# Will this change to a Trainium2 kernel pass its check?

The kernel runs 3 model parts in a row (pe, gru, lumina) on the 8 cores of one Trainium2 chip. It is written with Tile and Bass and kept as a source tree under src/, which a build step joins into one file. The check builds it, runs it in the instruction-level simulator with the race detector on, and compares the outputs with a reference. The source before the change passes.

## The change

~~~diff
--- a/src/common/arena.py
+++ b/src/common/arena.py
@@ -12,8 +12,6 @@
         self.used = used
     def __getitem__(self, name):
         self.used.add(name)
-        return super().__getitem__(name)
-    def read(self, name):
         return super().__getitem__(name)
 class Arena:
     def __init__(self, nc):
--- a/src/gru/load.py
+++ b/src/gru/load.py
@@ -26,5 +26,5 @@
         k["gb_ol"].append(stream.load(sp, t["gb_ol"][32 * g : 32 * g + 32, :], ins["gru_b_o"][at : at + c.OUT_W].partition_broadcast(32)))
     return k
 def last_rows(nc, t, stream):
-    return [stream.load(nc.sync, t["gxl"][32 * g : 32 * g + 32, :], t.read("y_g")[64:96, c.OUT_W * (g % 2) : c.OUT_W * (g % 2) + c.OUT_W]) for g in range(4)]
+    return [stream.load(nc.sync, t["gxl"][32 * g : 32 * g + 32, :], t["y_g"][64:96, c.OUT_W * (g % 2) : c.OUT_W * (g % 2) + c.OUT_W]) for g in range(4)]
 
--- a/src/gru/out.py
+++ b/src/gru/out.py
@@ -25,7 +25,8 @@
     v = nc.vector
     for ticket in tk["gb_o"] + tk["gb_ol"] + tk["gxl"]:
         stream.need(v, ticket)
-    s.rs.up(v.tensor_tensor(out=t["gyp"][:, :], in0=t.read("y_g")[0:64, 0:768], in1=t["gb_o"][:, :], op=ALU.add))
+    s.y0.wait(v, 1)
+    s.rs.up(v.tensor_tensor(out=t["gyp"][:, :], in0=t["y_g"][0:64, 0:768], in1=t["gb_o"][:, :], op=ALU.add))
     s.rs.up(v.tensor_tensor(out=t["gxl"][:, :], in0=t["gxl"][:, :], in1=t["gb_ol"][:, :], op=ALU.add))
 def add_early(nc, a, t, s):
     s.rs.wait(nc.vector, 1)
--- a/src/gru/section.py
+++ b/src/gru/section.py
@@ -8,19 +8,21 @@
 FREES = (5, 11, 17, 19)
 def section(tc, a, t, k, ins, stream, tk, every):
     nc = tc.nc
-    s = Sems(tc, "g", own="ho fin", pe="pb pt pr pz pn pe pl dn fm ht bt", act="r z n hl da kp", dve="dv h t1 t2 zh om on hm yp yl fy y st fi fo hr rs",
+    s = Sems(tc, "g", own="ho fin", pe="pb pt pr pz pn pe pl dn fm ht bt yr", act="r z n hl da kp y0", dve="y1 dv h t1 t2 zh om on hm yp yl fy y st fi fo hr rs",
              pool="rv rp")
     done = {}
     a.used.clear()
     with tc.tile_critical(name="gru", done=done):
-        tk["gxl"] = load.last_rows(nc, t, stream)
         e = iter(range(mlp.M))
         for b in range(3):
             drive.all_rows(nc, a, t, s, stream, tk, b)
         drive.first_state(nc, a, t, k, s, stream, tk)
         for b in range(3, 6):
             drive.all_rows(nc, a, t, s, stream, tk, b)
-        down_e(nc, a, t, s, e, 5)
+        s.da.wait(nc.tensor, 2)
+        s.dv.wait(nc.tensor, 3)
+        mlp.turn_back(nc, a, t, k, s)
+        down_e(nc, a, t, s, e, 3)
         for gate in (0, 2, 1):
             drive.share(nc, a, t, s, stream, tk, 0, gate)
         for step in range(c.STEPS):
@@ -39,18 +41,10 @@
             recur.turn_state(nc, a, t, k, s, step, "on")
             down_e(nc, a, t, s, e, 2 if step + 1 < c.STEPS else 0)
         out.last(nc, a, t, s)
-        tk |= {"lw_o": [], "lw_gu": []}
-        for part in range(3):
-            s.dn.wait(nc.sync, part + 1)
-            tk["lw_o"] += l_load.w_o(nc, t, ins, stream, part)
-            if part < 2:
-                s.hm.wait(nc.sync, 2 * part + 3)
-                tk["lw_gu"].append(l_load.gate_up(nc, t, ins, stream, part))
-        s.dn.wait(nc.sync, 4)
-        tk |= l_load.rows(nc, t, every, stream)
         recur.store_rest(nc, a, t, s, 0)
         for b in (1, 3, 5):
             drive.store_all(nc, a, t, s, b)
+        mlp.store_rows(nc, a, t, s, 0)
         for step in range(c.STEPS):
             if step:
                 recur.keep(nc, t, s, step)
@@ -62,6 +56,19 @@
         recur.store_main(nc, a, t, s, 0)
         for b in (0, 2, 4):
             drive.store_all(nc, a, t, s, b)
+        mlp.store_rows(nc, a, t, s, 1)
+        s.y0.wait(nc.sync, 1)
+        s.y1.wait(nc.sync, 1)
+        tk["gxl"] = load.last_rows(nc, t, stream)
+        tk |= {"lw_o": [], "lw_gu": []}
+        for part in range(3):
+            s.dn.wait(nc.sync, part + 1)
+            tk["lw_o"] += l_load.w_o(nc, t, ins, stream, part)
+            if part < 2:
+                s.hm.wait(nc.sync, 2 * part + 3)
+                tk["lw_gu"].append(l_load.gate_up(nc, t, ins, stream, part))
+        s.dn.wait(nc.sync, 4)
+        tk |= l_load.rows(nc, t, every, stream)
         for step in range(c.STEPS):
             recur.products(nc, a, t, s, step)
             recur.store_main(nc, a, t, s, step + 1)
--- a/src/pe/front.py
+++ b/src/pe/front.py
@@ -7,19 +7,19 @@
 def names(op, *numbers):
     return " ".join(f"{op}{n}" for n in numbers)
 LAST = attention.PER * len(attention.BLOCKS)
-PE = """H14 T0 H8 T1 H5 c0 H3 T2 B K0 c1 T3 Q0 c2 T4 x0 V0 c3 T5 c4 T6 K1 c5 T7 T8 y0 K2 T9 x1 V1 k0 q0
+PE = """H6 A H8 T0 H8 T1 H5 c0 H3 T2 B K0 c1 T3 Q0 c2 T4 x0 V0 c3 T5 c4 T6 K1 c5 T7 T8 y0 K2 T9 x1 V1 k0 q0
         K3 x2 V2a x3 V2b k1 k2 s0 Q1a V3a s1 s2 w0 Q1b k3 s3 w1 V3b y1 q1 s4 w2 V4 w3 s5 w4 s6 w5 Q2a s7 s8 w6 Q2b
         s9 w7 y2 s10 w8 q2 s11 w9
         """ + " ".join(f"s{n + 2} w{n}" for n in range(10, LAST - 2)) + f" w{LAST - 2} w{LAST - 1}"
 ACT = "T0 T1 c0 W T2 B K0 c1 T3 Q0 c2 T4 V0 c3 T5 c4 T6 K1 c5 T7 T8 K2 T9 V1 K3 V2 e0 e1 e2 Q1 e3 V3 e4 V4 e5 e6 e7 Q2 " + names("e", *range(8, LAST))
-DVE = """S0 G0 N0 S1 G1 S2 N1 G2 A W N2 S3 G3 S4 N3 G4 S5 x0 N4 G5 S6 X0 N5 G6 S7 N6 G7 S8 N7 G8 S9 N8 G9 y0 x1 N9
+DVE = """S0 G0 A N0 S1 G1 S2 N1 G2 W N2 S3 G3 S4 N3 G4 S5 x0 N4 G5 S6 X0 N5 G6 S7 N6 G7 S8 N7 G8 S9 N8 G9 y0 x1 N9
          Y0 X1 x2 k0 x3 X2 q0 X3 Z0 k1 k2 k3 y1 q1 Y1 Z1 d0 y2 Y2 Z2 q2 d1 d2 d3 d4"""
 POOL = "R0 R1 D0 R2 D1 R3 D2 R4 D3 R5 D4 R6 D5 R7 R8 R9"
 TURNS = Turns(pe=PE, act=ACT, dve=DVE)
 UNIT = {"K": 0, "Q": 1, "k": 0, "q": 1, "x": 0, "y": 1, "X": 0, "Y": 1}
 def section(tc, a, t, k, ins, stream):
     nc, tk = tc.nc, {}
-    s = Sems(tc, "pf", own="ws fg fin", pe="bm tr ct pj rt nr pv st2 po fl qt", act="be ht cs qb vv ex ln qs",
+    s = Sems(tc, "pf", own="ws fg fin", pe="gt bm tr ct pj rt nr pv st2 po fl qt", act="be ht cs qb vv ex ln qs",
              dve="vec st ag hr t1 qc ro sq nk kb bd cl fm rc nd", pool="ve rs cd bz")
     def pe(order):
         for op, i, part in steps(order):
@@ -30,6 +30,8 @@
                 ln_a.transpose(nc, a, t, k, s, i)
             elif op == "B":
                 ln_a.biases(nc, a, t, s, stream, tk)
+            elif op == "A":
+                ln_a.turn_vectors(nc, a, t, s, stream, tk)
             elif op == "H":
                 warm(nc, a, t, i, 7)
             elif op in "xy":
@@ -70,7 +72,7 @@
             elif op == "N":
                 ln_a.normalize(nc, t, s, i)
             elif op == "A":
-                ln_a.gain(nc, t, s, stream, tk)
+                ln_a.gain(nc, a, t, s)
             elif op == "W":
                 ln_a.scale_weights(nc, t, s, stream, tk, nc.vector, range(4, 8))
             elif op in "xy":
@@ -95,11 +97,11 @@
     with tc.tile_critical(name="pe_front", done=done):
         tk.update(l_load.cond(nc, t, ins, stream))
         tk.update(load.first(nc, t, ins, stream))
-        load.tables(nc, t, ins, stream, tk, nc.gpsimd, 0)
+        for j in range(2):
+            load.tables(nc, t, ins, stream, tk, nc.gpsimd, j)
         pe("H6 M")
         mod.silu(nc, a, t, s)
         nc.scalar.preload_act_table_set("natural_log_exp_and_others")
-        load.tables(nc, t, ins, stream, tk, nc.scalar, 1)
         tk.update(load.second(nc, t, s, ins, stream, tk))
         tk.update(l_load.modulation(nc, t, ins, stream))
         s.bz.up(nc.gpsimd.memset(t["bvrow"][:, :], 0.0))
--- a/src/pe/ln_a.py
+++ b/src/pe/ln_a.py
@@ -3,14 +3,22 @@
 from src.pe import config as c
 AF = mybir.ActivationFunctionType
 ALU = mybir.AluOpType
-def gain(nc, t, s, stream, tk):
-    stream.need(nc.vector, tk["gb"][0])
-    s.vec.up(nc.vector.tensor_copy(t["gain"][:, :], t["gb_a"][:, 0, :]))
+def turn_vectors(nc, a, t, s, stream, tk):
+    for j, ticket in enumerate(tk["gb"]):
+        stream.need(nc.tensor, ticket)
+        for ch in range(c.K):
+            last = nc.tensor.matmul(a.bank(5, 1, at=8 * j + ch), lhsT=t["gb_row"][:, j, ch :: c.K], rhs=t["ones"][0:1, 0:1], start=True, stop=True, skip_group_check=True)
+    s.gt.up(last)
+def gain(nc, a, t, s):
+    s.gt.wait(nc.vector, 1)
+    nc.vector.tensor_copy(t["gain"][:, :], a.bank(5, 8))
+    s.vec.up(nc.vector.tensor_copy(t["gb_a"][:, :], a.bank(5, 8, at=8)))
 def biases(nc, a, t, s, stream, tk):
     pe = nc.tensor
-    for ticket in [tk["gb"][1]] + tk["w"] + tk["b"]:
+    for ticket in tk["w"] + tk["b"]:
         stream.need(pe, ticket)
-    b_a, one = t["gb_a"][:, 1, :], t["ones"][0:1, 0:1]
+    s.vec.wait(pe, 1)
+    b_a, one = t["gb_a"], t["ones"][0:1, 0:1]
     for m in range(2):
         for ch in range(c.K):
             pe.matmul(a.bank(6, 1, at=m), lhsT=t["wraw"][:, m, ch, :], rhs=b_a[:, ch : ch + 1], start=ch == 0, stop=False)
--- a/src/pe/load.py
+++ b/src/pe/load.py
@@ -11,7 +11,7 @@
         k["x", i] = stream.load(sp, t["x"][:, i, :], x[:, i, :])
         for m, name in weights.get(i, ()):
             k["w"].append(stream.load(sp, t["wraw"][:, m, :, :], ins[name].rearrange("(p j) n -> p j n", j=8)))
-    k["gb"] = [stream.load(act, t["gb_a"][:, j, :], ins[name].rearrange("(p j) -> p j", j=8)) for j, name in enumerate(("pe_g_a", "pe_b_a"))]
+    k["gb"] = [stream.load(act, t["gb_row"][:, j, :], ins[name][:].partition_broadcast(1)) for j, name in enumerate(("pe_g_a", "pe_b_a"))]
     k["b"] = [stream.load(act, t["braw"][:, j, :], ins[name][:].partition_broadcast(1)) for j, name in enumerate(("pe_b_q", "pe_b_k", "pe_b_v"))]
     return k
 def own_rows(nc, t, ins):
--- a/src/pe/mlp.py
+++ b/src/pe/mlp.py
@@ -35,16 +35,20 @@
     s.dn.wait(nc.vector, i + 1)
     s.xm.wait(nc.vector, 2)
     s.yt.up(nc.vector.scalar_tensor_tensor(t["gxT"][:, ch, :], g_part(a, i), t["vec"][:, 48 + ch : 49 + ch], t["xT"][:, ch, :], ALU.mult, ALU.add))
-def turn_back(nc, a, t, k, s, which):
-    s.ge.wait(nc.tensor, M)
-    for i in which:
-        ch = CHUNKS[i]
-        s.yt.wait(nc.tensor, i + 1)
-        last = nc.tensor.transpose(a.bank_bf(4, 128, rows=slice(0, 96), at=128 * ch), t["gxT"][:, ch, :], k.ident)
-    s.yr.up(last)
-def store_rows(nc, a, t, s):
-    s.yr.wait(nc.scalar, s.yr.count())
-    s.y.up(nc.scalar.copy(t["y_g"][:, :], a.bank_bf(4, 1024, rows=slice(0, 96))))
+ROW_BANKS = (5, 7)
+def turn_back(nc, a, t, k, s):
+    for ch in range(8):
+        last = nc.tensor.transpose(a.bank_bf(ROW_BANKS[ch // 4], 128, rows=slice(0, 96), at=128 * (ch % 4)), t["gxT"][:, ch, :], k.ident)
+        if ch % 4 == 3:
+            s.yr.up(last)
+def store_rows(nc, a, t, s, half):
+    eng = nc.vector if half else nc.scalar
+    s.yr.wait(eng, half + 1)
+    out, ps = t["y_g"][:, 512 * half : 512 * half + 512], a.bank_bf(ROW_BANKS[half], 512, rows=slice(0, 96))
+    if half:
+        s.y1.up(eng.tensor_copy(out, ps))
+    else:
+        s.y0.up(eng.copy(out, ps))
 def down_e(nc, a, t, i):
     for n in range(2):
         last = nc.tensor.matmul(a.bank(6, rows=slice(64 * n, 64 * n + 64)), lhsT=t["hid"][:, i, 96:160], rhs=t["w_down"][:, i, 512 * n : 512 * n + 512], start=i == 0, stop=False, skip_group_check=True)
--- a/src/pe/mlp_section.py
+++ b/src/pe/mlp_section.py
@@ -6,7 +6,7 @@
 from src.pe import ln_m, mlp
 def section(tc, a, t, k, ins, stream, tk, every):
     nc = tc.nc
-    s = Sems(tc, "pm", own="ge yt y fin", pe="mt gt lt lp up dn yr", pool="ld", dve="mc lf lw lc se gm xm lq ls lb lf2")
+    s = Sems(tc, "pm", own="ge yt fin", pe="mt gt lt lp up dn", pool="ld", dve="mc lf lw lc se gm xm lq ls lb lf2")
     done = {}
     a.used.clear()
     with tc.tile_critical(name="pe_mlp", done=done):
@@ -31,10 +31,8 @@
         s.lc.wait(nc.tensor, 1)
         for i in range(8):
             mlp.down_g(nc, a, t, s, stream, tk, i)
-        mlp.turn_back(nc, a, t, k, s, range(8))
         for m in range(mlp.M):
             mlp.gelu(nc, a, t, s, m)
-        mlp.store_rows(nc, a, t, s)
         tables.duplicate(nc, t, s, stream, tk)
         s.gm.up(nc.vector.memset(t["gh0"][:, :], 0.0))
         ln_m.residual(nc, a, t, s)
@@ -47,5 +45,5 @@
         for i in range(8):
             fold.projections(nc, t, s, stream, tk, range(3 * i, 3 * i + 3) if i < 2 else range(i + 4, i + 5))
             mlp.finish_g(nc, a, t, s, i)
-        close(nc, a, s, done, "dve act pe pool", [(s.ge, ["hid"]), (s.yt, ["gxT", 0, 1]), (s.y, ["y_g", 2])], [every])
+        close(nc, a, s, done, "dve act pe pool", [(s.ge, ["hid", 2]), (s.yt, ["gxT", 0, 1])], [every])
 
--- a/src/pe/out.py
+++ b/src/pe/out.py
@@ -2,14 +2,11 @@
 from src.pe import config as c
 def buffers(nc):
     return nc.dram_tensor("y0_g", [c.ROWS - c.FIRST, c.D], BF), nc.dram_tensor("y0_e", [c.FIRST, c.D], BF)
-def sends_g(t, buf):
-    place = lambda rank: buf[:, :].rearrange("(t r i) f -> r t i f", t=6, r=8)[rank]
-    return [(place, t["y_g"][:, :])]
-def sends_e(t, buf):
-    place = lambda rank: buf[:, :].rearrange("(r m) (n f) -> r n m f", r=8, n=2)[rank]
-    return [(place, t["y_e"][:, :])]
-def store_g(nc, bufs, out, here):
-    return nc.sync.dma_start(out=out[c.FIRST :, :], in_=bufs[0][:, :], cond=here)
-def store_e(nc, bufs, out, here):
-    return nc.sync.dma_start(out=out[0 : c.FIRST, :], in_=bufs[1][:, :], cond=here)
+def sends(t, bufs):
+    g = lambda rank: bufs[0][:, :].rearrange("(t r i) f -> r t i f", t=6, r=8)[rank]
+    e = lambda rank: bufs[1][:, :].rearrange("(r m) (n f) -> r n m f", r=8, n=2)[rank]
+    return [(g, t["y_g"][:, :]), (e, t["y_e"][:, :])]
+def store(nc, bufs, out, here):
+    return (nc.sync.dma_start(out=out[c.FIRST :, :], in_=bufs[0][:, :], cond=here),
+            nc.sync.dma_start(out=out[0 : c.FIRST, :], in_=bufs[1][:, :], cond=here))
 
--- a/src/pe/plan.py
+++ b/src/pe/plan.py
@@ -16,7 +16,8 @@
     "vec": ("D", 3136, (128, 64), F32),
     "lbd": ("D", 3776, (128, 8), F32),
     "gain": ("D", 3328, (128, 8), F32),
-    "gb_a": ("D", 3424, (128, 2, 8), BF),
+    "gb_a": ("D", 3424, (128, 8), BF),
+    "gb_row": ("D", 55296, (1, 2, 1024), BF),
     "mv": ("D", 3456, (128, 16, 2), F32),
     "rs": ("D", 3584, (128, 16), F32),
     "beff": ("D", 3648, (128, 4), F32),
--- a/src/schedule.py
+++ b/src/schedule.py
@@ -44,23 +44,22 @@
     mlp_section.section(tc, a, t, k, ins, stream, tk, every)
     tc.no_sync_barrier()
     y0, y1 = pe_out.buffers(nc), gru_out.buffer(nc)
-    to_first(tc, pe_out.sends_g(t, y0[0]), [y0[0][:, :]], "y0")
-    tc.no_sync_barrier()
     def before_norm():
         tc.no_sync_barrier()
         gru_section.section(tc, a, t, k, ins, stream, tk, every)
     arrived = exchange.gather(tc, t["hn_all"][:, :, :, :], t["hn_own"][:, :, :], "R p q i -> S p R q i", hold=True, body=before_norm)
-    order.behind(tc, pe_out.store_g(nc, y0, outs[0], pid == 0), arrived, "as below")
     tc.no_sync_barrier()
-    to_first(tc, pe_out.sends_e(t, y0[1]) + gru_out.sends(t, y1), [y0[1][:, :], y1[:, :]], "y1")
+    to_first(tc, pe_out.sends(t, y0), [x[:, :] for x in y0], "y0")
     flag = l_true_max.load_flag(nc, t)
     def before_heads():
         sections.attend(tc, a, t, k, ins, stream, tk)
         l_true_max.again(tc, a, t, k, flag)
     exchange.scatter(tc, [(t["lrecv"][:, :, :, :], t["lsend"][:, :, :, :])], "R p S n i -> S p R n i", before_heads)
+    to_first(tc, gru_out.sends(t, y1), [y1[:, :]], "y1")
+    tc.no_sync_barrier()
     sections.project(tc, a, t, k, ins, stream, tk)
     arrived = exchange.gather(tc, t["lh2_all"][:, :, :, :], t["lh2_own"][:, :, :], "R p q i -> S p R q i")
-    for store in (pe_out.store_e(nc, y0, outs[0], pid == 0), nc.sync.dma_start(out=outs[1][:, :], in_=y1[:, :], cond=pid == 0)):
+    for store in (*pe_out.store(nc, y0, outs[0], pid == 0), nc.sync.dma_start(out=outs[1][:, :], in_=y1[:, :], cond=pid == 0)):
         order.behind(tc, store, arrived, "output stores run beside the layers' work, not beside the exchanges")
     sums = lambda u, body: exchange.scatter(tc, [(t[f"lpr{u}"][:, :], t[f"lps{u}"][:, :])], "R (S i) f -> S (R i) f", body)
     here = pid == 0, pid_act == 0
~~~

## Review

The diff adds the tile gb_row at offset 55296 of region D, shrinks gb_a, and moves the write of y_g into the gru section. Which tiles of src/pe/plan.py lie at or around 55296, and where are y_g and ones placed?

~~~text
$ cat -n src/pe/plan.py | sed -n '1,80p'
1	from src.common.arena import BF, F32, I32
2	PLAN = {
3	    "x": ("A", 0, (128, 10, 1024), BF),
4	    "hT": ("A", 20480, (128, 8, 1280), BF),
5	    "wraw": ("A", 40960, (128, 3, 8, 128), BF),
6	    "wqkv": ("A", 47104, (128, 3, 8, 128), BF),
7	    "hrow0": ("A", 53248, (128, 1024), BF),
8	    "hrow1": ("A", 55296, (128, 1024), BF),
9	    "hrow2": ("D", 30720, (128, 1024), BF),
10	    "qk0": ("A", 57344, (128, 2, 1280), BF),
11	    "csrow": ("A", 62464, (128, 2, 10, 32), BF),
12	    "w_down": ("A", 0, (128, 32, 1024), BF),
13	    "w_up0": ("B", 0, (128, 8, 2048), BF),
14	    "w_up1": ("B", 32768, (128, 8, 2048), BF),
15	    "w_o": ("C", 0, (128, 8, 1024), BF),
16	    "vec": ("D", 3136, (128, 64), F32),
17	    "lbd": ("D", 3776, (128, 8), F32),
18	    "gain": ("D", 3328, (128, 8), F32),
19	    "gb_a": ("D", 3424, (128, 2, 8), BF),
20	    "mv": ("D", 3456, (128, 16, 2), F32),
21	    "rs": ("D", 3584, (128, 16), F32),
22	    "beff": ("D", 3648, (128, 4), F32),
23	    "raw": ("D", 3680, (128, 2, 12), F32),
24	    "ksm": ("D", 3360, (128, 16), F32),
25	    "fm": ("D", 3808, (128, 8), F32),
26	    "flag": ("D", 3840, (1, 1), I32),
27	    "fmx": ("D", 2912, (128, 2, 3), F32),
28	    "cosT": ("D", 4096, (128, 1280), BF),
29	    "sinT": ("D", 6656, (128, 1280), BF),
30	    "Q": ("D", 9216, (128, 1280), BF),
31	    "K": ("D", 11776, (128, 1280), BF),
32	    "csdup": ("D", 19456, (128, 2, 10, 128), BF),
33	    "V": ("D", 14336, (128, 10, 192), BF),
34	    "bvrow": ("D", 18176, (128, 128), BF),
35	    "braw": ("D", 28672, (1, 3, 128), BF),
36	    "sq0": ("D", 25600, (128, 512), BF),
37	    "sq1": ("D", 26624, (128, 512), BF),
38	    "rope_tmp": ("D", 32768, (128, 2, 512), BF),
39	    "PT": ("D", 19456, (128, 3, 1024), BF),
40	    "nmx": ("D", 27648, (128, 10, 2), BF),
41	    "nmT": ("D", 28160, (128, 256), BF),
42	    "rc": ("D", 30720, (128, 2, 256), F32),
43	    "cl": ("D", 61440, (128, 2, 256), F32),
44	    "send": ("D", 34816, (128, 8, 160), BF),
45	    "recv": ("D", 37376, (128, 8, 160), BF),
46	    "xo_g": ("D", 39936, (96, 1024), BF),
47	    "xo_e": ("D", 41984, (128, 512), BF),
48	    "ls_a": ("D", 43008, (128, 1024), BF),
49	    "b_down": ("D", 46848, (1, 1024), BF),
50	    "b_o": ("D", 49152, (1, 1024), BF),
51	    "ls_m": ("D", 53248, (1, 1024), BF),
52	    "xb_g": ("D", 55296, (96, 1024), F32),
53	    "xb_e": ("D", 59392, (128, 512), F32),
54	    "h2T": ("D", 61440, (128, 8, 160), BF),
55	    "ones": ("D", 64000, (128, 128), BF),
56	    "vrow": ("D", 64256, (64, 128), BF),
57	    "hid": ("D", 4096, (128, 32, 160), BF),
58	    "lb_o": ("D", 19456, (1, 1024), BF),
59	    "xT": ("D", 19456, (128, 8, 96), F32),
60	    "tmp_e": ("D", 16640, (128, 512), F32),
61	    "h2_g": ("D", 25600, (96, 1024), BF),
62	    "h2_e": ("D", 27648, (128, 512), BF),
63	    "y_g": ("D", 28672, (96, 1024), BF),
64	    "y_e": ("D", 30720, (128, 512), BF),
65	}
~~~

gb_row takes 4096 bytes from D 55296 to 59392 on partition 0, exactly the range of xb_g (1024 F32). Hazard one: a load into xb_g before the turn_vectors products read gb_row. From src/pe/load.py: is xb_g loaded there, and on which queues do gb and the tables go?

~~~text
$ cat -n src/pe/load.py | sed -n '1,60p'
1	from concourse import bass
2	from src.common import rope
3	from src.pe import config as c
4	VECS = (("pe_g_m", 0, 8), ("pe_b_m", 8, 8), ("pe_b_up", 16, 32), ("pe_ls_m", 48, 8), ("pe_b_down", 56, 8))
5	def first(nc, t, ins, stream):
6	    k = {"w": [], "cs": []}
7	    sp, act = nc.sync, nc.scalar
8	    x = ins["pe_x"].rearrange("(n p) d -> p n d", p=128)
9	    weights = {2: ((1, "pe_w_k"), (0, "pe_w_q")), 3: ((2, "pe_w_v"),)}
10	    for i in range(c.TILES):
11	        k["x", i] = stream.load(sp, t["x"][:, i, :], x[:, i, :])
12	        for m, name in weights.get(i, ()):
13	            k["w"].append(stream.load(sp, t["wraw"][:, m, :, :], ins[name].rearrange("(p j) n -> p j n", j=8)))
14	    k["gb"] = [stream.load(act, t["gb_a"][:, j, :], ins[name].rearrange("(p j) -> p j", j=8)) for j, name in enumerate(("pe_g_a", "pe_b_a"))]
15	    k["b"] = [stream.load(act, t["braw"][:, j, :], ins[name][:].partition_broadcast(1)) for j, name in enumerate(("pe_b_q", "pe_b_k", "pe_b_v"))]
16	    return k
17	def own_rows(nc, t, ins):
18	    pid = nc.gpsimd.partition_id()
19	    g = ins["pe_x"][c.FIRST :, :].rearrange("(t s) d -> t s d", t=c.STEPS)
20	    for s in range(c.STEPS):
21	        nc.gpsimd.dma_start(out=t["xo_g"][16 * s : 16 * s + 16, :], in_=g[s, bass.ds(pid * 16, 16), :])
22	    for n in range(2):
23	        nc.gpsimd.dma_start(out=t["xo_e"][64 * n : 64 * n + 64, :], in_=ins["pe_x"][bass.ds(pid * 64, 64), 512 * n : 512 * n + 512])
24	def tables(nc, t, ins, stream, tk, queue, j):
25	    tk["cs"] += rope.load(stream, queue, ins[("pe_cos", "pe_sin")[j]], t["csrow"], j, ((0, 4), (512, 4), (1024, 2)))
26	def second(nc, t, s, ins, stream, tk):
27	    k = {}
28	    for ticket in tk["w"] + tk["cs"] + tk["gb"] + tk["b"]:
29	        stream.need(nc.sync, ticket)
30	    k["vec"] = [stream.load(nc.sync, t["vrow"][row : row + n, :], ins[name].rearrange("(c p) -> c p", p=128)) for name, row, n in VECS]
31	    k["ls_a"] = stream.load(nc.sync, t["ls_a"][:, :], ins["pe_ls_a"][:].partition_broadcast(128))
32	    w_o, w_up = (ins[n].rearrange("(c p) n -> p c n", p=128) for n in ("pe_w_o", "pe_w_up"))
33	    k["w_o"] = [stream.load(nc.sync, t["w_o"][:, 4 * m : 4 * m + 4, :], w_o[:, 4 * m : 4 * m + 4, :]) for m in range(2)]
34	    for half in range(2):
35	        k["w_up", half] = [stream.load(nc.sync, t[f"w_up{half}"][:, 2 * m : 2 * m + 2, :], w_up[:, 2 * m : 2 * m + 2, 2048 * half : 2048 * half + 2048]) for m in range(4)]
36	    k["row"] = {x: stream.load(nc.sync, t[x][:, :], ins[f"pe_{x}"][:].partition_broadcast(1)) for x in ("b_o", "ls_m", "b_down")}
37	    s.hr.wait(nc.sync, c.TILES)
38	    return k
39	def down(nc, t, ins, stream, parts):
40	    w = ins["pe_w_down"].rearrange("(c p) n -> p c n", p=128)
41	    return [stream.load(nc.sync, t["w_down"][:, 4 * m : 4 * m + 4, :], w[:, 4 * m : 4 * m + 4, :]) for m in parts]
~~~

load.py shows gb and b on nc.scalar, and second making nc.sync need w, cs, gb and b before vec; xb_g is not loaded there. Both tables of line 25 now go through nc.gpsimd. Hazard two: stream tickets and their ring of semaphores may depend on queue or order. How does stream.load, called in these lines, number and wait?

~~~text
$ cat -n src/common/stream.py | sed -n '1,60p'
1	DEPTH = 12
2	class Stream:
3	    def __init__(self, tc):
4	        self.tc = tc
5	        self.rings = {}
6	        self.seen = {}
7	    def load(self, queue, out, in_):
8	        key = str(queue.engine)
9	        if key not in self.rings:
10	            self.rings[key] = [0, [self.tc.alloc_semaphore(f"load_{key.split('.')[-1]}_{i}") for i in range(DEPTH)]]
11	        ring = self.rings[key]
12	        turn, sem = ring[0] // DEPTH, ring[1][ring[0] % DEPTH]
13	        if turn:
14	            queue.wait_ge(sem, 16 * turn)
15	        queue.dma_start(out=out, in_=in_).then_inc(sem, 16)
16	        ring[0] += 1
17	        return sem, 16 * (turn + 1)
18	    def need(self, engine, ticket):
19	        sem, value = ticket
20	        key = (str(engine.engine), sem.num)
21	        if value > self.seen.get(key, 0):
22	            engine.wait_ge(sem, value)
23	            self.seen[key] = value
~~~

Independent of the stream lines, hazard one stays open: gb_row and xb_g, both on D 55296 to 59392, need to be apart in time. Which lines of src write or read xb_g, y_g, gxT, gxl or gyp, and who sets ones?

~~~text
$ grep -rnE '"(xb_g|y_g|gxT|gxl|gyp|ones|gb_a|gb_row)"' src
src/pe/proj.py:23:            last = pe.matmul(place(a, own, n), lhsT=t["ones"][0:1, 0:96], rhs=t["lb_o"][:, cols], start=False, stop=False, skip_group_check=True)
src/pe/proj.py:26:                pe.matmul(a.bank(2, rows=slice(64 * f, 64 * f + 64)), lhsT=t["ones"][0:1, 0:64], rhs=t["lb_o"][:, 512 * f : 512 * f + 512], start=False, stop=False, skip_group_check=True)
src/pe/mlp.py:37:    s.yt.up(nc.vector.scalar_tensor_tensor(t["gxT"][:, ch, :], g_part(a, i), t["vec"][:, 48 + ch : 49 + ch], t["xT"][:, ch, :], ALU.mult, ALU.add))
src/pe/mlp.py:43:        last = nc.tensor.transpose(a.bank_bf(4, 128, rows=slice(0, 96), at=128 * ch), t["gxT"][:, ch, :], k.ident)
src/pe/mlp.py:47:    s.y.up(nc.scalar.copy(t["y_g"][:, :], a.bank_bf(4, 1024, rows=slice(0, 96))))
src/pe/mlp.py:57:            last = nc.tensor.matmul(a.bank(bank, rows=slice(64 * n, 64 * n + 64)), lhsT=t["ones"][0:1, 0:64], rhs=t[x][:, 512 * n : 512 * n + 512], start=bank == 1, stop=True, skip_group_check=True)
src/pe/attention_true_max.py:38:                nc.tensor.matmul(a.bank(pair + h, Q, at=Q * kt), lhsT=t["ones"][row, :], rhs=t["nmT"][row, :], start=False, stop=True)
src/pe/plan.py:19:    "gb_a": ("D", 3424, (128, 2, 8), BF),
src/pe/plan.py:52:    "xb_g": ("D", 55296, (96, 1024), F32),
src/pe/plan.py:55:    "ones": ("D", 64000, (128, 128), BF),
src/pe/plan.py:63:    "y_g": ("D", 28672, (96, 1024), BF),
src/pe/ln_m.py:85:        x = t["xb_g"][:, 512 * half + 128 * ch : 512 * half + 128 * ch + 128]
src/pe/ln_a.py:8:    s.vec.up(nc.vector.tensor_copy(t["gain"][:, :], t["gb_a"][:, 0, :]))
src/pe/ln_a.py:13:    b_a, one = t["gb_a"][:, 1, :], t["ones"][0:1, 0:1]
src/pe/mlp_section.py:50:        close(nc, a, s, done, "dve act pe pool", [(s.ge, ["hid"]), (s.yt, ["gxT", 0, 1]), (s.y, ["y_g", 2])], [every])
src/pe/load.py:14:    k["gb"] = [stream.load(act, t["gb_a"][:, j, :], ins[name].rearrange("(p j) -> p j", j=8)) for j, name in enumerate(("pe_g_a", "pe_b_a"))]
src/pe/qkv.py:116:        last = nc.tensor.matmul(ps, lhsT=t["ones"][:, :], rhs=t["bvrow"][:, :], start=False, stop=True)
src/pe/out.py:7:    return [(place, t["y_g"][:, :])]
src/gru/drive.py:21:        last = pe.matmul(out, lhsT=t["gxT"][:, q, :], rhs=t["w_in"][:, q, at : at + BLOCK], start=q == 0, stop=q == c.K - 1)
src/gru/section.py:16:        tk["gxl"] = load.last_rows(nc, t, stream)
src/gru/plan.py:8:    "gxT": ("D", 38656, (128, 8, 96), BF),
src/gru/plan.py:24:    "gyp": ("D", 61440, (64, 768), BF),
src/gru/plan.py:25:    "gxl": ("D", 62976, (128, 384), BF),
src/gru/load.py:29:    return [stream.load(nc.sync, t["gxl"][32 * g : 32 * g + 32, :], t.read("y_g")[64:96, c.OUT_W * (g % 2) : c.OUT_W * (g % 2) + c.OUT_W]) for g in range(4)]
src/gru/out.py:26:    for ticket in tk["gb_o"] + tk["gb_ol"] + tk["gxl"]:
src/gru/out.py:28:    s.rs.up(v.tensor_tensor(out=t["gyp"][:, :], in0=t.read("y_g")[0:64, 0:768], in1=t["gb_o"][:, :], op=ALU.add))
src/gru/out.py:29:    s.rs.up(v.tensor_tensor(out=t["gxl"][:, :], in0=t["gxl"][:, :], in1=t["gb_ol"][:, :], op=ALU.add))
src/gru/out.py:34:        s.yp.up(nc.vector.tensor_tensor(out=t["gyp"][:, at : at + w], in0=a.bank(bank, w, rows=slice(0, 64)), in1=t["gyp"][:, at : at + w], op=ALU.add))
src/gru/out.py:38:    s.yl.up(nc.vector.tensor_tensor(out=t["gyl"][:, :], in0=a.bank(0, c.OUT_W), in1=t["gxl"][:, :], op=ALU.add))
src/gru/out.py:43:    out = [(lambda rank: rows[rank, 0:4], t["gyp"][:, :])]
src/schedule.py:27:    nc.vector.memset(t["ones"][:, :], 1.0)
src/common/warm.py:2:    ones = t["ones"][:, :].unsqueeze(1).broadcast_to([128, times, 128])
src/common/warm.py:4:        nc.tensor.matmul(a.bank(bank, 128 * times).rearrange("p (n c) -> p n c", n=times), lhsT=t["ones"][:, :], rhs=ones, start=True, stop=True)
src/lumina/bound.py:18:    s.lp.up(nc.tensor.matmul(a.bank(0, 1, at=120), lhsT=t["ones"][0:1, :], rhs=t["lgs"][:, 2:3], start=True, stop=True))
src/lumina/attention_true_max.py:25:        nc.tensor.matmul(ps, lhsT=t["ones"][0:1, :], rhs=t["lnmT"][0:1, :], start=False, stop=True)
src/lumina/mod.py:22:        last = nc.tensor.matmul(a.bank(7, c.W, rows=row), lhsT=t["ones"][row, 0:1], rhs=t["bmod"][row, :], start=False, stop=True)
src/lumina/qkv.py:19:    s.pv.up(nc.tensor.matmul(ps, lhsT=t["ones"][0:1, :], rhs=t["lbv"][:, :], start=False, stop=True))
~~~

The ring of 12 waits on its own queue before reuse; need skips a wait only for an engine that it already made wait for that value or a higher one, so queue changes keep the tickets sound. Outside plan.py, xb_g shows just ln_m.py:85 by literal name. Which other tiles of region D, outside pe, meet gb_row at 55296 to 59392 or y_g at 28672 to 30720?

~~~text
$ grep -rnE '^ +"[a-z_A-Z0-9]+": \("D", (2[5-9]|30|4[0-9]|5[0-9]|6[0-9]|38)[0-9]{3}' src
src/pe/plan.py:9:    "hrow2": ("D", 30720, (128, 1024), BF),
src/pe/plan.py:35:    "braw": ("D", 28672, (1, 3, 128), BF),
src/pe/plan.py:36:    "sq0": ("D", 25600, (128, 512), BF),
src/pe/plan.py:37:    "sq1": ("D", 26624, (128, 512), BF),
src/pe/plan.py:40:    "nmx": ("D", 27648, (128, 10, 2), BF),
src/pe/plan.py:41:    "nmT": ("D", 28160, (128, 256), BF),
src/pe/plan.py:42:    "rc": ("D", 30720, (128, 2, 256), F32),
src/pe/plan.py:43:    "cl": ("D", 61440, (128, 2, 256), F32),
src/pe/plan.py:47:    "xo_e": ("D", 41984, (128, 512), BF),
src/pe/plan.py:48:    "ls_a": ("D", 43008, (128, 1024), BF),
src/pe/plan.py:49:    "b_down": ("D", 46848, (1, 1024), BF),
src/pe/plan.py:50:    "b_o": ("D", 49152, (1, 1024), BF),
src/pe/plan.py:51:    "ls_m": ("D", 53248, (1, 1024), BF),
src/pe/plan.py:52:    "xb_g": ("D", 55296, (96, 1024), F32),
src/pe/plan.py:53:    "xb_e": ("D", 59392, (128, 512), F32),
src/pe/plan.py:54:    "h2T": ("D", 61440, (128, 8, 160), BF),
src/pe/plan.py:55:    "ones": ("D", 64000, (128, 128), BF),
src/pe/plan.py:56:    "vrow": ("D", 64256, (64, 128), BF),
src/pe/plan.py:61:    "h2_g": ("D", 25600, (96, 1024), BF),
src/pe/plan.py:62:    "h2_e": ("D", 27648, (128, 512), BF),
src/pe/plan.py:63:    "y_g": ("D", 28672, (96, 1024), BF),
src/pe/plan.py:64:    "y_e": ("D", 30720, (128, 512), BF),
src/gru/plan.py:6:    "gtr": ("D", 27136, (128, 6, 64), BF),
src/gru/plan.py:7:    "gb_ol": ("D", 27904, (128, 384), BF),
src/gru/plan.py:8:    "gxT": ("D", 38656, (128, 8, 96), BF),
src/gru/plan.py:9:    "gsel": ("D", 40192, (97, 6, 32), BF),
src/gru/plan.py:10:    "gdrz": ("D", 55296, (97, 1536), BF),
src/gru/plan.py:11:    "gdn": ("D", 25600, (97, 768), BF),
src/gru/plan.py:12:    "gh": ("D", 40960, (128, 192), F32),
src/gru/plan.py:13:    "gh0": ("D", 41728, (128, 192), BF),
src/gru/plan.py:14:    "gzh": ("D", 42112, (128, 192), BF),
src/gru/plan.py:15:    "gon": ("D", 42496, (128, 192), BF),
src/gru/plan.py:16:    "ghT": ("D", 43008, (128, 6, 6, 32), BF),
src/gru/plan.py:17:    "gr": ("D", 45312, (128, 192), F32),
src/gru/plan.py:18:    "gz": ("D", 46080, (128, 192), F32),
src/gru/plan.py:19:    "gt": ("D", 49152, (128, 192), F32),
src/gru/plan.py:20:    "gn": ("D", 49920, (128, 192), F32),
src/gru/plan.py:21:    "glast": ("D", 50688, (128, 6, 32), BF),
src/gru/plan.py:22:    "gb_o": ("D", 51200, (64, 768), BF),
src/gru/plan.py:23:    "gom": ("D", 58368, (128, 192), F32),
(45 lines in all)
~~~

In the order inside the gru section, which the diff rearranges: what would the y_g turn follow, and where do the sync queue loads stand?

~~~text
$ cat -n src/gru/section.py | sed -n '1,80p'
1	from src.common.sems import Sems, close
2	from src.common.warm import warm
3	from src.gru import config as c
4	from src.gru import drive, load, out, recur
5	from src.lumina import fold, ln
6	from src.lumina import load as l_load
7	from src.pe import mlp
8	FREES = (5, 11, 17, 19)
9	def section(tc, a, t, k, ins, stream, tk, every):
10	    nc = tc.nc
11	    s = Sems(tc, "g", own="ho fin", pe="pb pt pr pz pn pe pl dn fm ht bt", act="r z n hl da kp", dve="dv h t1 t2 zh om on hm yp yl fy y st fi fo hr rs",
12	             pool="rv rp")
13	    done = {}
14	    a.used.clear()
15	    with tc.tile_critical(name="gru", done=done):
16	        tk["gxl"] = load.last_rows(nc, t, stream)
17	        e = iter(range(mlp.M))
18	        for b in range(3):
19	            drive.all_rows(nc, a, t, s, stream, tk, b)
20	        drive.first_state(nc, a, t, k, s, stream, tk)
21	        for b in range(3, 6):
22	            drive.all_rows(nc, a, t, s, stream, tk, b)
23	        down_e(nc, a, t, s, e, 5)
24	        for gate in (0, 2, 1):
25	            drive.share(nc, a, t, s, stream, tk, 0, gate)
26	        for step in range(c.STEPS):
27	            for gate in (0, 2, 1):
28	                recur.state_share(nc, a, t, s, stream, tk, step, gate)
29	            if step + 1 < c.STEPS:
30	                drive.share(nc, a, t, s, stream, tk, step + 1, 0)
31	                down_e(nc, a, t, s, e, 1)
32	                drive.share(nc, a, t, s, stream, tk, step + 1, 2)
33	                warm(nc, a, t, 1)
34	            else:
35	                out.early(nc, a, t, s, stream, tk)
36	            recur.turn_state(nc, a, t, k, s, step, "zh")
37	            if step + 1 < c.STEPS:
38	                drive.share(nc, a, t, s, stream, tk, step + 1, 1)
39	            recur.turn_state(nc, a, t, k, s, step, "on")
40	            down_e(nc, a, t, s, e, 2 if step + 1 < c.STEPS else 0)
41	        out.last(nc, a, t, s)
42	        tk |= {"lw_o": [], "lw_gu": []}
43	        for part in range(3):
44	            s.dn.wait(nc.sync, part + 1)
45	            tk["lw_o"] += l_load.w_o(nc, t, ins, stream, part)
46	            if part < 2:
47	                s.hm.wait(nc.sync, 2 * part + 3)
48	                tk["lw_gu"].append(l_load.gate_up(nc, t, ins, stream, part))
49	        s.dn.wait(nc.sync, 4)
50	        tk |= l_load.rows(nc, t, every, stream)
51	        recur.store_rest(nc, a, t, s, 0)
52	        for b in (1, 3, 5):
53	            drive.store_all(nc, a, t, s, b)
54	        for step in range(c.STEPS):
55	            if step:
56	                recur.keep(nc, t, s, step)
57	            recur.gates(nc, a, t, s, step)
58	            recur.store_rest(nc, a, t, s, step + 1)
59	        for ticket in tk["gh0"]:
60	            stream.need(nc.vector, ticket)
61	        s.h.up(nc.vector.tensor_copy(t["gh"][:, :], t["gh0"][:, :]))
62	        recur.store_main(nc, a, t, s, 0)
63	        for b in (0, 2, 4):
64	            drive.store_all(nc, a, t, s, b)
65	        for step in range(c.STEPS):
66	            recur.products(nc, a, t, s, step)
67	            recur.store_main(nc, a, t, s, step + 1)
68	            if step == 3:
69	                out.residuals(nc, t, s, stream, tk)
70	        out.add_last(nc, a, t, s)
71	        s.yl.wait(nc.vector, 1)
72	        ln.stats(nc, t, s, t["gyl"][:, :])
73	        out.add_early(nc, a, t, s)
74	        down_e(nc, a, t, s, e, 5)
75	        ln.mix(nc, a, t, k, s, 2)
76	        ln.unmix(nc, a, t, s, 2)
77	        ln.rstd(nc, t, k, s)
78	        ln.normalize_first(nc, t, s)
79	        down_e(nc, a, t, s, e, 5)
80	        ln.transpose(nc, a, t, k, s, t["lh1"], 2, 3)
~~~

The removed read() of arena.py bypassed the used set. What do the Arena and its used set do with a tile that is read by name in the gru section?

~~~text
$ cat -n src/common/arena.py | sed -n '1,80p'
1	from concourse import mybir
2	BF = mybir.dt.bfloat16
3	F32 = mybir.dt.float32
4	I32 = mybir.dt.int32
5	SIZE = {BF: 2, F32: 4, I32: 4}
6	REGIONS = {"A": (0, 65536), "B": (65536, 65536), "C": (131072, 16384), "D": (147456, 65344)}
7	TOTAL = 212800
8	BANK = 512
9	class Tensors(dict):
10	    def __init__(self, used):
11	        super().__init__()
12	        self.used = used
13	    def __getitem__(self, name):
14	        self.used.add(name)
15	        return super().__getitem__(name)
16	    def read(self, name):
17	        return super().__getitem__(name)
18	class Arena:
19	    def __init__(self, nc):
20	        self.nc = nc
21	        base = -(-nc.sbuf_base // 32) * 32
22	        self.slab = nc.alloc_sbuf_tensor("arena_slab", [128, TOTAL], mybir.dt.uint8)
23	        self.base = base
24	        self.pairs = [nc.alloc_psum_tensor(f"banks{2 * i}{2 * i + 1}", [128, 2 * BANK], F32) for i in range(4)]
25	        self.used = set()
26	        self.t = Tensors(self.used)
27	    def place(self, plan):
28	        for name, (region, offset, shape, dtype) in plan.items():
29	            start, room = REGIONS[region]
30	            size = SIZE[dtype]
31	            for n in shape[1:]:
32	                size *= n
33	            assert offset % 32 == 0 and offset + size <= room, (name, offset, size, room)
34	            assert name not in self.t, name
35	            self.t[name] = self.nc.alloc_sbuf_tensor_at(name, list(shape), dtype, offset=self.base + start + offset)
36	        return self.t
37	    def bank(self, i, cols=BANK, rows=slice(0, 128), at=0):
38	        start = BANK * (i % 2) + at
39	        assert start + cols <= 2 * BANK
40	        self.used.add(i // 2)
41	        return self.pairs[i // 2][rows, start : start + cols]
42	    def bank_bf(self, i, cols=2 * BANK, rows=slice(0, 128), at=0):
43	        return self.bank(i, cols // 2, rows, at // 2).bitcast(BF)
44	    def whole(self, *names):
45	        out = []
46	        for n in names:
47	            x = self.pairs[n] if isinstance(n, int) else dict.__getitem__(self.t, n)
48	            out.append(x[tuple(slice(None) for _ in x.shape)])
49	        return out
50	    def touched(self, *but):
51	        names = [n for n in self.used if n not in but]
52	        return self.whole(*sorted(names, key=str))
~~~

Arena shows that __getitem__ adds a tile to used, so y_g in gru joins what close touches. Section lines 17 to 25 show turn_back would follow drive b 0 to 5. Hazard three: banks 5 and 7. Which banks does drive write per block and which da and dv counts release them, given the new waits for da 2 and dv 3?

~~~text
$ cat -n src/gru/drive.py | sed -n '1,75p'
1	from src.gru import config as c
2	R, Z, N = 0, 1, 2
3	BLOCK, BANKS = 384, (0, 1, 2, 5, 7, 3)
4	def rows(g):
5	    return slice(32 * g, 32 * g + 32)
6	def selectors(nc, t, k, s):
7	    s.se.up(nc.vector.memset(t["gsel"][:, :, :], 0.0))
8	    s.se.wait(nc.vector, 1)
9	    nc.vector.memset(t["gsel"][96:97, :, :], 1.0)
10	    s.se.up(nc.vector.tensor_copy(t["gsel"][0:96, :, 0:16], k.ident[0:96, 0:96].rearrange("p (t i) -> p t i", t=c.STEPS)))
11	def all_rows(nc, a, t, s, stream, tk, b):
12	    pe = nc.tensor
13	    if b == 0:
14	        for ticket in tk["w_in"]:
15	            stream.need(pe, ticket)
16	    if b == 5:
17	        s.hm.wait(pe, 1)
18	    at = BLOCK * b
19	    out = a.bank(BANKS[b], BLOCK, rows=slice(0, 96))
20	    for q in range(c.K):
21	        last = pe.matmul(out, lhsT=t["gxT"][:, q, :], rhs=t["w_in"][:, q, at : at + BLOCK], start=q == 0, stop=q == c.K - 1)
22	    s.pb.up(last)
23	def driven(t, at, w):
24	    return t["gdrz"][:, at : at + w] if at < 1536 else t["gdn"][:, at - 1536 : at - 1536 + w]
25	def store_all(nc, a, t, s, b):
26	    src, out = a.bank(BANKS[b], BLOCK, rows=slice(0, 96)), driven(t, BLOCK * b, BLOCK)[0:96]
27	    if b % 2:
28	        s.pb.wait(nc.scalar, b + 1)
29	        s.da.up(nc.scalar.copy(out, src))
30	    else:
31	        s.pb.wait(nc.vector, b + 1)
32	        s.dv.up(nc.vector.tensor_copy(out, src))
33	def share(nc, a, t, s, stream, tk, step, gate):
34	    pe = nc.tensor
35	    for ticket in tk["gb"]:
36	        stream.need(pe, ticket)
37	    (s.r, s.z, s.t2)[gate].wait(pe, step)
38	    s.dv.wait(pe, gate + 1)
39	    s.da.wait(pe, gate + 1)
40	    for g in range(c.FOLD):
41	        pe.matmul(a.bank(gate, c.W, rows(g)), lhsT=t["gsel"][:, step, :], rhs=driven(t, c.D * gate + c.W * g, c.W), start=True, stop=gate == 2, skip_group_check=True)
42	def first_state(nc, a, t, k, s, stream, tk):
43	    for ticket in tk["gh0"]:
44	        stream.need(nc.tensor, ticket)
45	    s.h.wait(nc.tensor, 1)
46	    s.pt.up(turn(nc, a, t["gh0"], k, True, True))
47	def turn(nc, a, part, k, start, stop):
48	    nc.tensor.matmul(a.bank(3, 128), lhsT=part[:, 0:128], rhs=k.ident, start=start, stop=stop, skip_group_check=True)
49	    for half in range(2):
50	        last = nc.tensor.matmul(a.bank(4, 128, rows=slice(64 * half, 64 * half + 64)), lhsT=part[:, 128:192], rhs=k.ident, start=start, stop=stop, skip_group_check=True)
51	    return last
~~~

BANKS puts b 3 in bank 5 with da 2 and b 4 in bank 7 with dv 3, so turn_back's two waits clear both stores. Open: later writers of banks 5 and 7, and y_g now needed past the gru section for sends. Which lumina tiles of region D lie at 28672 to 30720 or at 55296 to 59392, the range of gb_row?

~~~text
$ grep -rnE '^ +"[a-z_A-Z0-9]+": \("D", (1[6-9]|2[0-9]|30|4[6-9]|5[0-9])[0-9]{3},' src/lumina
src/lumina/plan.py:6:    "lvrow": ("D", 18688, (12, 128), BF),
src/lumina/plan.py:7:    "condb": ("D", 18944, (128, 12), BF),
src/lumina/plan.py:14:    "sinL": ("D", 18944, (128, 256), BF),
src/lumina/plan.py:43:    "hn_all": ("D", 22528, (128, 8, 6, 32), BF),
~~~

Among the lumina D tiles in the grepped offset bands, hn_all ends at 22528 plus 3072, below 28672; offsets below 16000 remain unseen. Hazard four: gyp (D 61440 to 62976) is now sent after the scatter whose body, before_heads, calls sections.attend. Which lumina tiles lie over 61440 to 63744?

~~~text
$ cat -n src/lumina/plan.py | sed -n '1,80p'
1	from src.common.arena import BF, F32, I32
2	EARLY = {
3	    "w_mod": ("A", 0, (128, 12, 1152), BF),
4	    "modv": ("D", 14336, (65, 384), F32),
5	    "bmod": ("D", 64512, (65, 384), BF),
6	    "lvrow": ("D", 18688, (12, 128), BF),
7	    "condb": ("D", 18944, (128, 12), BF),
8	    "lwraw": ("C", 0, (128, 12, 576), BF),
9	    "lgrow": ("C", 13824, (3, 128), BF),
10	    "lcs": ("C", 14080, (128, 2, 2, 32), BF),
11	    "lcsdup": ("C", 14336, (128, 2, 2, 128), BF),
12	    "modrow": ("C", 15360, (72, 128), F32),
13	    "cosL": ("C", 15872, (128, 256), BF),
14	    "sinL": ("D", 18944, (128, 256), BF),
15	    "modT": ("D", 15104, (128, 72), F32),
16	    "scaleT": ("D", 15392, (128, 72), F32),
17	    "modb": ("D", 15680, (128, 72), BF),
18	    "lbias": ("D", 3904, (128, 16), F32),
19	    "lgv": ("D", 3968, (128, 4), F32),
20	    "lraw": ("D", 4000, (128, 12), F32),
21	    "lmv": ("D", 4064, (128, 4), F32),
22	    "lbv": ("D", 64512, (1, 192), BF),
23	    "lgp": ("D", 64256, (1, 128), BF),
24	    "lgs": ("D", 3008, (1, 4), BF),
25	    "lsb": ("D", 2944, (128, 4), F32),
26	    "lflag": ("D", 2976, (1, 1), I32),
27	    "lwqkv": ("D", 31744, (128, 6, 576), BF),
28	}
29	PLAN = {
30	    "lw_oa": ("A", 0, (128, 8, 1536), BF),
31	    "lw_ob": ("A", 24576, (128, 4, 1536), BF),
32	    "lw_gate": ("B", 0, (128, 12, 512), BF),
33	    "lw_up": ("B", 12288, (128, 12, 512), BF),
34	    "lw_down": ("A", 36864, (128, 4, 1536), BF),
35	    "mod2": ("D", 4096, (128, 384), F32),
36	    "mod3": ("D", 5632, (128, 384), F32),
37	    "mod4": ("D", 7168, (128, 384), F32),
38	    "mod5": ("D", 8704, (128, 384), F32),
39	    "lt32": ("D", 10240, (128, 384), F32),
40	    "lxm": ("D", 11776, (128, 384), F32),
41	    "lh1": ("D", 15872, (128, 384), BF),
42	    "hn_own": ("A", 36864, (128, 6, 32), BF),
43	    "hn_all": ("D", 22528, (128, 8, 6, 32), BF),
44	    "hn2": ("A", 37248, (128, 6, 256), BF),
45	    "lqg": ("A", 40320, (128, 3, 256), BF),
46	    "lsq": ("A", 41856, (128, 3, 256), BF),
47	    "lq0": ("A", 43392, (128, 3, 256), BF),
48	    "lrs": ("A", 44928, (128, 3, 256), BF),
49	    "ltmp": ("A", 46464, (128, 3, 256), BF),
50	    "lrope": ("A", 48000, (128, 3, 256), BF),
51	    "lk2": ("A", 49536, (64, 256), BF),
52	    "lV": ("A", 50048, (128, 2, 320), BF),
53	    "lP": ("A", 51328, (128, 3, 2, 256), BF),
54	    "lln": ("A", 60416, (128, 768), F32),
55	    "lnmx": ("A", 54400, (128, 4), BF),
56	    "lnmT": ("A", 54432, (128, 256), BF),
57	    "lrc": ("A", 54944, (128, 3, 256), F32),
58	    "lsend": ("A", 58016, (128, 8, 2, 32), BF),
59	    "lrecv": ("A", 59040, (128, 8, 2, 32), BF),
60	    "lrb": ("A", 60064, (128, 4, 32), BF),
61	    "lmodh": ("B", 27648, (128, 384), F32),
62	    "lh2": ("B", 29184, (128, 384), BF),
63	    "lh2_own": ("B", 29952, (128, 12, 32), BF),
64	    "lh2_all": ("B", 30720, (128, 8, 12, 32), BF),
65	    "lsg": ("B", 36864, (128, 4, 256), F32),
66	    "lhid": ("B", 40960, (128, 4, 256), BF),
67	    "lps0": ("B", 43008, (128, 1536), BF),
68	    "lps1": ("B", 46080, (128, 1536), BF),
69	    "lpr0": ("B", 49152, (128, 1536), BF),
70	    "lpr1": ("B", 52224, (128, 1536), BF),
71	    "lout0": ("B", 55296, (128, 1536), BF),
72	    "lout1": ("B", 58368, (128, 1536), BF),
73	    "ly0": ("B", 64512, (128, 384), BF),
74	    "ly1": ("B", 62464, (128, 384), BF),
75	}
~~~

No lumina tile covers 28672 to 30720, 55296 to 59392 or 61440 to 63744 of D, so those overlaps are closed there; lwqkv starts at 31744, where y_e ends. Hazard five: bank 5 columns 0 to 15 in the PE front, named by turn_vectors in the diff. Which pe code uses which banks, and who waits on vec?

~~~text
$ grep -rnE '(transpose|matmul)\(a\.bank|= a\.bank|return a\.bank|s\.vec\.|BANK|xb_' src/pe
src/pe/proj.py:6:    return a.bank(n, rows=slice(0, 96)) if own == "g" else a.bank(2)
src/pe/proj.py:26:                pe.matmul(a.bank(2, rows=slice(64 * f, 64 * f + 64)), lhsT=t["ones"][0:1, 0:64], rhs=t["lb_o"][:, 512 * f : 512 * f + 512], start=False, stop=False, skip_group_check=True)
src/pe/proj.py:35:                last = nc.tensor.matmul(a.bank(2, rows=slice(64 * f, 64 * f + 64)), lhsT=t["recv"][:, ch, c.G :], rhs=t["w_o"][:, ch, 512 * f : 512 * f + 512], start=False, stop=ch == 7, skip_group_check=True)
src/pe/proj.py:40:    s.xc.up(nc.scalar.copy(t["xb_" + own][:, 512 * n : 512 * n + 512], place(a, own, n)))
src/pe/mlp.py:6:UP_BANKS = (0, 1, 4, 5)
src/pe/mlp.py:15:    ps = a.bank(UP_BANKS[m % 4], 160)
src/pe/mlp.py:21:    s.ge.up(nc.scalar.activation(t["hid"][:, m, :], a.bank(UP_BANKS[m % 4], 160), AF.Gelu_apprx_tanh, bias=t["vec"][:, 16 + m : 17 + m]))
src/pe/mlp.py:32:    return a.bank(2 + i % 2, 96, at=96 * (i // 2))
src/pe/mlp.py:43:        last = nc.tensor.transpose(a.bank_bf(4, 128, rows=slice(0, 96), at=128 * ch), t["gxT"][:, ch, :], k.ident)
src/pe/mlp.py:50:        last = nc.tensor.matmul(a.bank(6, rows=slice(64 * n, 64 * n + 64)), lhsT=t["hid"][:, i, 96:160], rhs=t["w_down"][:, i, 512 * n : 512 * n + 512], start=i == 0, stop=False, skip_group_check=True)
src/pe/mlp.py:57:            last = nc.tensor.matmul(a.bank(bank, rows=slice(64 * n, 64 * n + 64)), lhsT=t["ones"][0:1, 0:64], rhs=t[x][:, 512 * n : 512 * n + 512], start=bank == 1, stop=True, skip_group_check=True)
src/pe/mlp.py:63:    s.y.up(v.tensor_tensor(out=t["y_e"][:, :], in0=t["xb_e"][:, :], in1=t["tmp_e"][:, :], op=ALU.add))
src/pe/attention_true_max.py:20:                ps = a.bank(h, w)
src/pe/attention_true_max.py:26:            ps = a.bank_bf(4 + h, 128, rows=row)
src/pe/attention_true_max.py:37:                nc.tensor.matmul(a.bank(pair + h, Q, at=Q * kt), lhsT=t["K"][head(h), 128 * j : 128 * j + 128], rhs=t["Q"][head(h), q], start=True, stop=False)
src/pe/attention_true_max.py:38:                nc.tensor.matmul(a.bank(pair + h, Q, at=Q * kt), lhsT=t["ones"][row, :], rhs=t["nmT"][row, :], start=False, stop=True)
src/pe/attention_true_max.py:44:                nc.tensor.matmul(a.bank(bank, Q, at=Q * h), lhsT=t["V"][:, j, 64 * h : 64 * h + 128], rhs=p[:, 512 * h + Q * kt : 512 * h + Q * kt + Q],
src/pe/plan.py:52:    "xb_g": ("D", 55296, (96, 1024), F32),
src/pe/plan.py:53:    "xb_e": ("D", 59392, (128, 512), F32),
src/pe/ln_m.py:12:    s.vt.up(nc.tensor.transpose(a.bank_bf(3, 64, at=64), t["vrow"][:, :], k.ident[0:64, 0:64]))
src/pe/ln_m.py:15:    s.vec.up(nc.scalar.copy(t["vec"][:, :], a.bank_bf(3, 64, at=64)))
src/pe/ln_m.py:33:    s.vec.wait(nc.tensor, 1)
src/pe/ln_m.py:49:    s.hr.up(norm.normalize(nc, t["h2_" + own][:, :], t["xb_" + own][:, :], mv(t, own)[:, 0:1], rs(t, own)))
src/pe/ln_m.py:55:            ps = a.bank_bf(4 + ch // 5, 96, at=128 * (ch % 5))
src/pe/ln_m.py:62:            last = nc.tensor.transpose(a.bank_bf(3 - j // 2, 128, at=128 * (j % 2)), h[:, 128 * j : 128 * j + 128], k.ident)
src/pe/ln_m.py:73:    s.vec.wait(eng, 1)
src/pe/ln_m.py:85:        x = t["xb_g"][:, 512 * half + 128 * ch : 512 * half + 128 * ch + 128]
src/pe/ln_m.py:86:        last = nc.tensor.transpose(a.bank(6 + half, 96, at=96 * ch), x, k.ident32[0:96, 0:96])
src/pe/ln_a.py:8:    s.vec.up(nc.vector.tensor_copy(t["gain"][:, :], t["gb_a"][:, 0, :]))
src/pe/ln_a.py:16:            pe.matmul(a.bank(6, 1, at=m), lhsT=t["wraw"][:, m, ch, :], rhs=b_a[:, ch : ch + 1], start=ch == 0, stop=False)
src/pe/ln_a.py:17:        pe.matmul(a.bank(6, 1, at=m), lhsT=t["braw"][:, m, :], rhs=one, start=False, stop=True)
src/pe/ln_a.py:18:    row = a.bank(6, 128, rows=slice(0, 1), at=64)
src/pe/ln_a.py:28:    s.vec.wait(eng, 1)
src/pe/ln_a.py:55:    ps, h = a.bank_bf(i % 2), t[f"hrow{i % 3}"]
src/pe/ln_a.py:61:    ps = a.bank_bf(i % 2).rearrange("p (c r) -> p c r", c=c.K)
src/pe/attention.py:29:            last = nc.tensor.matmul(a.bank(pair_of(n) + h, Q, at=Q * kt), lhsT=t["K"][head(h), 128 * j : 128 * j + 128], rhs=t["Q"][head(h), q], start=True, stop=True, skip_group_check=True)
src/pe/attention.py:48:            last = nc.tensor.matmul(a.bank(2 + b % 2, Q, at=Q * h), lhsT=t["V"][:, j, 64 * h : 64 * h + 128], rhs=t["PT"][:, n % 3, 512 * h + Q * kt : 512 * h + Q * kt + Q],
src/pe/attention.py:87:    s.fl.up(nc.tensor.matmul(a.bank(0, 128, rows=slice(0, 1)), lhsT=t["fm"][:, 5:6], rhs=k.ident32[:, :], start=True, stop=True))
src/pe/qkv.py:8:BANK = (2, 3, 2, 3, 7, 6, 2)
src/pe/qkv.py:9:TURN_BANK = (4, 5, 4, 7, 7, 6, 7)
(50 lines in all)
~~~

The transposes of ln_a.py use banks 0 and 1, biases bank 6, in the changed kernel after vec; TURN_BANK and UP_BANKS include 5, and xb_g is written in proj.py:40 by nc.scalar. Still open: the bank of the c steps before B, and gru writers of banks 5 and 7 after turn_back. Which lines of src address those banks, directly or by a variable?

~~~text
$ grep -rnE 'bank(_bf)?\((5|7|[2-6] \+|bank|b,|g|gate|half|[A-Z_]+\[|j|m)|BANKS? = |bank in |, bank|bank = |ps = a\.bank_bf\([3-7]|warm\(nc, a, t, [1-9]\)' src
src/pe/mlp.py:6:UP_BANKS = (0, 1, 4, 5)
src/pe/mlp.py:15:    ps = a.bank(UP_BANKS[m % 4], 160)
src/pe/mlp.py:21:    s.ge.up(nc.scalar.activation(t["hid"][:, m, :], a.bank(UP_BANKS[m % 4], 160), AF.Gelu_apprx_tanh, bias=t["vec"][:, 16 + m : 17 + m]))
src/pe/mlp.py:32:    return a.bank(2 + i % 2, 96, at=96 * (i // 2))
src/pe/mlp.py:55:    for x, bank in (("b_down", 6), ("ls_m", 1)):
src/pe/mlp.py:57:            last = nc.tensor.matmul(a.bank(bank, rows=slice(64 * n, 64 * n + 64)), lhsT=t["ones"][0:1, 0:64], rhs=t[x][:, 512 * n : 512 * n + 512], start=bank == 1, stop=True, skip_group_check=True)
src/pe/attention_true_max.py:26:            ps = a.bank_bf(4 + h, 128, rows=row)
src/pe/attention_true_max.py:30:    q, bank = slice(BLOCKS[b], BLOCKS[b] + Q), 2 + b % 2
src/pe/attention_true_max.py:44:                nc.tensor.matmul(a.bank(bank, Q, at=Q * h), lhsT=t["V"][:, j, 64 * h : 64 * h + 128], rhs=p[:, 512 * h + Q * kt : 512 * h + Q * kt + Q],
src/pe/attention_true_max.py:48:        nc.vector.reciprocal(rc, a.bank(bank, Q, rows=head(1 - h), at=Q * h))
src/pe/attention_true_max.py:50:        attend.weigh(nc, out, cut(a.bank(bank, Q, rows=head(h), at=Q * h)), cut(rc))
src/pe/ln_m.py:55:            ps = a.bank_bf(4 + ch // 5, 96, at=128 * (ch % 5))
src/pe/ln_m.py:77:            scale(nc, t, s, eng, ch, t["h2T"][:, ch, 0:96], a.bank_bf(4 + ch // 5, 96, at=128 * (ch % 5)))
src/pe/ln_m.py:86:        last = nc.tensor.transpose(a.bank(6 + half, 96, at=96 * ch), x, k.ident32[0:96, 0:96])
src/pe/ln_m.py:94:        s.xm.up(v.tensor_tensor(out=t["xT"][:, cut, :], in0=a.bank(6 + half, 384).rearrange("p (c r) -> p c r", c=4), in1=shift, op=ALU.add))
src/pe/attention.py:48:            last = nc.tensor.matmul(a.bank(2 + b % 2, Q, at=Q * h), lhsT=t["V"][:, j, 64 * h : 64 * h + 128], rhs=t["PT"][:, n % 3, 512 * h + Q * kt : 512 * h + Q * kt + Q],
src/pe/attention.py:59:    v, bank, last = nc.vector, 2 + b % 2, b + 1 == len(BLOCKS)
src/pe/attention.py:63:        s.cl.up(v.tensor_scalar(cl[head(h)], a.bank(bank, Q, rows=head(1 - h), at=Q * h), FLOOR, None, ALU.max))
src/pe/attention.py:79:        s.nd.up(attend.weigh(nc, out, cut(a.bank(bank, Q, rows=head(h), at=Q * h)), cut(rc[head(h)])))
src/pe/attention.py:84:    warm(nc, a, t, 7)
src/pe/attention.py:88:    warm(nc, a, t, 6)
src/pe/qkv.py:8:BANK = (2, 3, 2, 3, 7, 6, 2)
src/pe/qkv.py:9:TURN_BANK = (4, 5, 4, 7, 7, 6, 7)
src/pe/qkv.py:12:V_BANK = 6
src/pe/qkv.py:33:        last = nc.tensor.transpose(a.bank_bf(4 + x % 2, 128, at=128 * n), t["csdup"][:, j, tile + n, :], k.ident)
src/pe/qkv.py:39:    s.cs.up(nc.scalar.copy(out, a.bank_bf(4 + x % 2, 128 * w).rearrange("q (n p) -> q p n", n=w)))
src/pe/qkv.py:51:        last = nc.tensor.matmul(a.bank(BANK[m], n), lhsT=t["wqkv"][:, col, ch, :], rhs=t["hT"][:, ch, at : at + n], start=ch == 0, stop=ch == c.K - 1, skip_group_check=True)
src/pe/qkv.py:58:    s.qb.up(nc.scalar.activation(t["qk0"][:, col, at : at + n], a.bank(BANK[m], n), AF.Identity, bias=t["beff"][:, col : col + 1]))
src/pe/qkv.py:64:    s.rt.up(nc.tensor.matmul(a.bank(TURN_BANK[m], n), lhsT=k.rot, rhs=t["qk0"][:, col, at : at + n], start=True, stop=True, skip_group_check=True))
src/pe/qkv.py:72:    s.t1.up(nc.vector.tensor_tensor(out=tmp, in0=a.bank(TURN_BANK[m], n), in1=t["sinT"][:, cols], op=ALU.mult))
src/pe/qkv.py:88:    s.nr.up(nc.tensor.matmul(a.bank(BANK[m], n), lhsT=k.head_mean, rhs=t[f"sq{m % 2}"][:, 0:n], start=True, stop=True, skip_group_check=True))
src/pe/qkv.py:92:    s.nk.up(nc.vector.tensor_reduce(out=t["ksm"][:, at : at + 1], in_=a.bank(BANK[m], n), axis=AX.X, op=ALU.max))
src/gru/drive.py:3:BLOCK, BANKS = 384, (0, 1, 2, 5, 7, 3)
src/gru/drive.py:19:    out = a.bank(BANKS[b], BLOCK, rows=slice(0, 96))
src/gru/drive.py:26:    src, out = a.bank(BANKS[b], BLOCK, rows=slice(0, 96)), driven(t, BLOCK * b, BLOCK)[0:96]
src/gru/drive.py:41:        pe.matmul(a.bank(gate, c.W, rows(g)), lhsT=t["gsel"][:, step, :], rhs=driven(t, c.D * gate + c.W * g, c.W), start=True, stop=gate == 2, skip_group_check=True)
src/gru/recur.py:17:            out = a.bank(gate, c.W, rows(g), at=c.W if gate == 2 else 0)
src/gru/section.py:33:                warm(nc, a, t, 1)
src/gru/section.py:87:        warm(nc, a, t, 6)
src/gru/out.py:10:    for at, w, bank in HALVES:
(76 lines in all)
~~~

qkv.py:33 puts c steps in bank 4 + x % 2, so c0 uses bank 4 and c1 bank 5, behind B, which waits vec 1. That closes the front bank. Later gru writers were not all shown: out.py HALVES, and the place of gyl, stay open. Does the check accept the changed kernel?

## Verdict

1. The change turns gain and bias rows on the tensor engine, moves the y_g turn into gru, delays its sends and later loads.
2. gb_row covers D 55296 to 59392, the place of xb_g. The tensor engine reads it in step A; xb_g is written at proj.py:40, in a later phase. gru gdrz also lies there; its early bias load was not read. No lumina tile does (lumina/plan.py).
3. Bank 5: step A writes columns 0 to 15. c0 uses bank 4, c1 bank 5 (qkv.py:33). B precedes c1 and waits vec 1, raised after both copies.
4. turn_back reuses banks 5 and 7 (drive.py:3). da 2 follows the bank 5 store, dv 3 the bank 7 store (drive.py:25-32). The first store needs pb 4 and the second pb 5, both issued earlier, so no cycle shows.
5. gru gxT ends at 38656 + 1536 = 40192, where gsel starts, so turn_back finds it whole.
6. y_g, 28672 to 30720, meets no lumina tile; gb_ol ends at 27904 + 768 = 28672. The residual waits y0, and its gxl ticket follows nc.sync's waits on y0 and y1.
7. gyp is sent after attend; no lumina tile covers 61440 to 63744.
8. Stream rings wait per queue (stream.py:13-17), so moved loads keep valid tickets.
9. Open: banks in HALVES of gru/out.py, the place of gyl, the body of close, and M's banks. These weigh most, but likely hold. The kernel likely passes.

Forecast: passes.

## The check

~~~text
tile_stack_pe_gru_lumina.py: 50 modules, 2257 lines
Relative error of output 0 in the simulator: 3.136e-03
Relative error of output 1 in the simulator: 4.564e-03
Relative error of output 2 in the simulator: 5.013e-03
1 passed
~~~

## What the pass rests on

The check printed 1 passed, with relative errors 3.136e-03, 4.564e-03 and 5.013e-03. The reuse of bank 7 rests on the wait for dv 3. In the changed section, what stands between all_rows, turn_back and the vector's store_all of block 4?

~~~text
$ cat -n src/gru/section.py | sed -n '9,75p'
9	def section(tc, a, t, k, ins, stream, tk, every):
10	    nc = tc.nc
11	    s = Sems(tc, "g", own="ho fin", pe="pb pt pr pz pn pe pl dn fm ht bt yr", act="r z n hl da kp y0", dve="y1 dv h t1 t2 zh om on hm yp yl fy y st fi fo hr rs",
12	             pool="rv rp")
13	    done = {}
14	    a.used.clear()
15	    with tc.tile_critical(name="gru", done=done):
16	        e = iter(range(mlp.M))
17	        for b in range(3):
18	            drive.all_rows(nc, a, t, s, stream, tk, b)
19	        drive.first_state(nc, a, t, k, s, stream, tk)
20	        for b in range(3, 6):
21	            drive.all_rows(nc, a, t, s, stream, tk, b)
22	        s.da.wait(nc.tensor, 2)
23	        s.dv.wait(nc.tensor, 3)
24	        mlp.turn_back(nc, a, t, k, s)
25	        down_e(nc, a, t, s, e, 3)
26	        for gate in (0, 2, 1):
27	            drive.share(nc, a, t, s, stream, tk, 0, gate)
28	        for step in range(c.STEPS):
29	            for gate in (0, 2, 1):
30	                recur.state_share(nc, a, t, s, stream, tk, step, gate)
31	            if step + 1 < c.STEPS:
32	                drive.share(nc, a, t, s, stream, tk, step + 1, 0)
33	                down_e(nc, a, t, s, e, 1)
34	                drive.share(nc, a, t, s, stream, tk, step + 1, 2)
35	                warm(nc, a, t, 1)
36	            else:
37	                out.early(nc, a, t, s, stream, tk)
38	            recur.turn_state(nc, a, t, k, s, step, "zh")
39	            if step + 1 < c.STEPS:
40	                drive.share(nc, a, t, s, stream, tk, step + 1, 1)
41	            recur.turn_state(nc, a, t, k, s, step, "on")
42	            down_e(nc, a, t, s, e, 2 if step + 1 < c.STEPS else 0)
43	        out.last(nc, a, t, s)
44	        recur.store_rest(nc, a, t, s, 0)
45	        for b in (1, 3, 5):
46	            drive.store_all(nc, a, t, s, b)
47	        mlp.store_rows(nc, a, t, s, 0)
48	        for step in range(c.STEPS):
49	            if step:
50	                recur.keep(nc, t, s, step)
51	            recur.gates(nc, a, t, s, step)
52	            recur.store_rest(nc, a, t, s, step + 1)
53	        for ticket in tk["gh0"]:
54	            stream.need(nc.vector, ticket)
55	        s.h.up(nc.vector.tensor_copy(t["gh"][:, :], t["gh0"][:, :]))
56	        recur.store_main(nc, a, t, s, 0)
57	        for b in (0, 2, 4):
58	            drive.store_all(nc, a, t, s, b)
59	        mlp.store_rows(nc, a, t, s, 1)
60	        s.y0.wait(nc.sync, 1)
61	        s.y1.wait(nc.sync, 1)
62	        tk["gxl"] = load.last_rows(nc, t, stream)
63	        tk |= {"lw_o": [], "lw_gu": []}
64	        for part in range(3):
65	            s.dn.wait(nc.sync, part + 1)
66	            tk["lw_o"] += l_load.w_o(nc, t, ins, stream, part)
67	            if part < 2:
68	                s.hm.wait(nc.sync, 2 * part + 3)
69	                tk["lw_gu"].append(l_load.gate_up(nc, t, ins, stream, part))
70	        s.dn.wait(nc.sync, 4)
71	        tk |= l_load.rows(nc, t, every, stream)
72	        for step in range(c.STEPS):
73	            recur.products(nc, a, t, s, step)
74	            recur.store_main(nc, a, t, s, step + 1)
75	            if step == 3:
~~~

hm 1, for which nc.tensor waits before block 5, may come before or after the vector's store of block 4. Which engine raises hm, and from which call?

~~~text
$ cat -n src/gru/recur.py | sed -n '1,75p'
1	from concourse import mybir
2	from src.gru import config as c
3	from src.gru.drive import N, R, Z, rows, turn
4	AF = mybir.ActivationFunctionType
5	ALU = mybir.AluOpType
6	def state_share(nc, a, t, s, stream, tk, step, gate):
7	    pe = nc.tensor
8	    if step == 0 and gate == 0:
9	        for ticket in tk["w_back"]:
10	            stream.need(pe, ticket)
11	    if gate == 0:
12	        s.hm.wait(pe, step + 1)
13	        s.hl.wait(pe, 2 * step + 2)
14	    at = c.D * gate
15	    for q in range(c.K):
16	        for g in range(c.FOLD):
17	            out = a.bank(gate, c.W, rows(g), at=c.W if gate == 2 else 0)
18	            last = pe.matmul(out, lhsT=t["ghT"][:, step, q, :], rhs=t["w_back"][:, q, at + c.W * g : at + c.W * g + c.W],
19	                             start=gate == 2 and q == 0, stop=q == c.K - 1, skip_group_check=True)
20	    (s.pr, s.pz, s.pn)[gate].up(last)
21	def gates(nc, a, t, s, step):
22	    s.pr.wait(nc.scalar, step + 1)
23	    s.t1.wait(nc.scalar, step)
24	    s.r.up(nc.scalar.activation(t["gr"][:, :], a.bank(R, c.W), AF.Sigmoid))
25	    s.pz.wait(nc.scalar, step + 1)
26	    s.om.wait(nc.scalar, step)
27	    s.z.up(nc.scalar.activation(t["gz"][:, :], a.bank(Z, c.W), AF.Sigmoid))
28	    s.t2.wait(nc.scalar, step + 1)
29	    s.on.wait(nc.scalar, step)
30	    s.n.up(nc.scalar.activation(t["gn"][:, :], t["gt"][:, :], AF.Tanh))
31	def products(nc, a, t, s, step):
32	    v = nc.vector
33	    s.r.wait(v, step + 1)
34	    s.pn.wait(v, step + 1)
35	    s.n.wait(v, step)
36	    s.t1.up(v.tensor_tensor(out=t["gt"][:, :], in0=a.bank(N, c.W, at=c.W), in1=t["gr"][:, :], op=ALU.mult))
37	    s.t1.wait(v, step + 1)
38	    s.t2.up(v.tensor_tensor(out=t["gt"][:, :], in0=a.bank(N, c.W), in1=t["gt"][:, :], op=ALU.add))
39	    s.z.wait(v, step + 1)
40	    s.h.wait(v, step + 1)
41	    s.pt.wait(v, step + 1)
42	    s.zh.up(v.tensor_tensor(out=t["gzh"][:, :], in0=t["gz"][:, :], in1=t["gh"][:, :], op=ALU.mult))
43	    s.om.up(v.tensor_scalar(t["gom"][:, :], t["gz"][:, :], -1.0, 1.0, ALU.mult, ALU.add))
44	    s.n.wait(v, step + 1)
45	    s.om.wait(v, step + 1)
46	    s.on.up(v.tensor_tensor(out=t["gon"][:, :], in0=t["gom"][:, :], in1=t["gn"][:, :], op=ALU.mult))
47	def turn_state(nc, a, t, k, s, step, which):
48	    if which == "zh":
49	        s.zh.wait(nc.tensor, step + 1)
50	        turn(nc, a, t["gzh"], k, True, False)
51	    else:
52	        s.on.wait(nc.tensor, step + 1)
53	        s.pt.up(turn(nc, a, t["gon"], k, False, True))
54	def cut(x):
55	    return x.rearrange("p (g i) -> p g i", g=c.FOLD)
56	def store_main(nc, a, t, s, n):
57	    s.pt.wait(nc.vector, n + 1)
58	    if n < c.STEPS:
59	        s.hm.up(nc.vector.tensor_copy(t["ghT"][:, n, 0:4, :], cut(a.bank(3, 128))))
60	        if n:
61	            s.on.wait(nc.vector, n)
62	            s.h.up(nc.vector.tensor_tensor(out=t["gh"][:, :], in0=t["gzh"][:, :], in1=t["gon"][:, :], op=ALU.add))
63	    else:
64	        s.hm.up(nc.vector.tensor_copy(t["glast"][:, 0:4, 16:32], cut(a.bank(3, 128))[:, :, 0:16]))
65	def store_rest(nc, a, t, s, n):
66	    s.pt.wait(nc.scalar, n + 1)
67	    for half in range(2):
68	        p = slice(64 * half, 64 * half + 64)
69	        src = cut(a.bank(4, 128, rows=p))[:, half::2, :]
70	        if n < c.STEPS:
71	            s.hl.up(nc.scalar.copy(t["ghT"][p, n, 4:6, :], src))
72	        else:
73	            s.hl.up(nc.scalar.copy(t["glast"][p, 4:6, 16:32], src[:, :, 0:16]))
74	def keep(nc, t, s, n):
75	    s.hm.wait(nc.scalar, n + 1)
~~~

recur.py:56-59 answers that nc.vector raises hm 1 in store_main, and section.py:56-58 places its three block stores after that, so hm 1 does not cover the block 4 read. Does the check catch turn_back when the wait for dv 3 is removed?

The wait for dv 3 in src/gru/section.py:23 holds nc.tensor until nc.vector has copied block 4 out of bank 7 into gdn. turn_back then writes its last four transposes into the same bank. The wait for da 2 covers bank 5, read by nc.scalar, and hm 1 is raised before the vector's block stores. Without dv 3 nothing read orders the transposes behind the vector's read of bank 7, so the race detector should report a race there.

~~~diff
--- a/src/gru/section.py
+++ b/src/gru/section.py
@@ -20,7 +20,6 @@
         for b in range(3, 6):
             drive.all_rows(nc, a, t, s, stream, tk, b)
         s.da.wait(nc.tensor, 2)
-        s.dv.wait(nc.tensor, 3)
         mlp.turn_back(nc, a, t, k, s)
         down_e(nc, a, t, s, e, 3)
         for gate in (0, 2, 1):
~~~

Data race: the race detector should raise RaceCondition between a transpose of turn_back on nc.tensor and the vector's tensor_copy of block 4 in store_all, on PSUM bank 7.

~~~text
tile_stack_pe_gru_lumina.py: 50 modules, 2256 lines
E   concourse.bass_interp.WorkerRaceCondition: Worker process crashed during simulation: 1 (exit code 1), 2 (exit code 1), 3 (exit code 1), 4 (exit code 1), 5 (exit code 1), 6 (exit code 1), 7 (exit code 1), 8 (exit code 1)
E   Worker 1 raised bass_rust.PsumBankConflict: PSUM bank conflict (core 0): PE WRITE(banks67) and the earlier DVE READ(banks67) both use PSUM bank 7, partitions 0-31, and nothing orders them: the earlier instruction is DVE instruction #223 and engine PE is only synchronized with DVE instructions through #220. Two engines may not access one 2048-byte PSUM bank within the same 32-partition quadrant at the same time, reads included and whether or not their bytes overlap (here partitions 0-95 on DVE and 0-95 on PE): the bank is one single-ported RAM per partition and the hardware does not arbitrate. On trn2 the NEFF runs to completion and NRT reports TRAINIUM_NC_ERROR_TYPE_PSUM_COLLISION (NRT_EXEC_COMPLETED_WITH_ERR, code 1004), a colliding read can return corrupted data and a colliding Activation or DVE write is mostly dropped; measured for every pairing of a PE write, an Activation read or write and a DVE read or write in one block, clean across quadrants and across banks. Order the two with a semaphore wait, or put them on different banks. (neuron-cc's scheduler fences such pairs, in
E   Prior Instruction I-3920 : DVE TensorCopy wait:S[pe_0]>=8 out=[dt.bfloat16@timed_kernel/gdn_202_set:[[768, 96], [1, 384]]] in=[dt.float32@banks67_set+512:[[1024, 96], [1, 384]]]  update:S[dve_1]++1 layer=timed_kernel
E   Current Instruction I-3138 :  PE Matmult out=[dt.bfloat16@banks67_set+1024:[[2048, 96], [1, 128]]] in=[dt.bfloat16@timed_kernel/cst_94_set:[[640, 128], [1, 128]], dt.bfloat16@timed_kernel/gxT_199_set+384:[[768, 128], [1, 96]]] start_tensor_calc=True stop_tensor_calc=True is_transpose=True tile_size=(128, 128) tile_position=(0, 0)  layer=timed_kernel
E   Prior READ AP: PhysicalAccessPattern(ap=[[1024, 96], [1, 384]], offset=512, dtype=dt.float32, dynamic_ap_info=None, memref='banks67', memsetref='banks67_set', shape_register=None, bass_ap=None)
E   Current WRITE AP: PhysicalAccessPattern(ap=[[2048, 96], [1, 128]], offset=1024, dtype=dt.bfloat16, dynamic_ap_info=None, memref='banks67', memsetref='banks67_set', shape_register=None, bass_ap=None)
E   Prior Instruction Traceback:
E     File "test_sim_stack_pe_gru_lumina.py", line 1161, in test_tile_stack_pe_gru_lumina
E       _rtest()
E     File "test_sim_stack_pe_gru_lumina.py", line 867, in test_tile_stack_pe_gru_lumina
E       _ret = tile_stack_pe_gru_lumina_kernel(tc, ins, outs)
E     File "src/main.py:8, in tile_stack_pe_gru_lumina_kernel
E       schedule__run(tc, ins, outs)
E     File "src/schedule.py:50, in schedule__run
E       arrived = common_exchange__gather(tc, t["hn_all"][:, :, :, :], t["hn_own"][:, :, :], "R p q i -> S p R q i", hold=True, body=before_norm)
E     File "src/common/exchange.py:13, in common_exchange__gather
E       body()
E     File "src/schedule.py:49, in before_norm
E       gru_section__section(tc, a, t, k, ins, stream, tk, every)
E     File "src/gru/section.py:57, in gru_section__section
E       gru_drive__store_all(nc, a, t, s, b)
E     File "src/gru/drive.py:32, in gru_drive__store_all
E       s.dv.up(nc.vector.tensor_copy(out, src))
E   Current Instruction Traceback:
E     File "test_sim_stack_pe_gru_lumina.py", line 1161, in test_tile_stack_pe_gru_lumina
E       _rtest()
E     File "test_sim_stack_pe_gru_lumina.py", line 867, in test_tile_stack_pe_gru_lumina
E       _ret = tile_stack_pe_gru_lumina_kernel(tc, ins, outs)
E     File "src/main.py:8, in tile_stack_pe_gru_lumina_kernel
E       schedule__run(tc, ins, outs)
E     File "src/schedule.py:50, in schedule__run
E       arrived = common_exchange__gather(tc, t["hn_all"][:, :, :, :], t["hn_own"][:, :, :], "R p q i -> S p R q i", hold=True, body=before_norm)
E     File "src/common/exchange.py:13, in common_exchange__gather
E       body()
E     File "src/schedule.py:49, in before_norm
E       gru_section__section(tc, a, t, k, ins, stream, tk, every)
E     File "src/gru/section.py:23, in gru_section__section
E       pe_mlp__turn_back(nc, a, t, k, s)
E     File "src/pe/mlp.py:41, in pe_mlp__turn_back
E       last = nc.tensor.transpose(a.bank_bf(pe_mlp__ROW_BANKS[ch // 4], 128, rows=slice(0, 96), at=128 * (ch % 4)), t["gxT"][:, ch, :], k.ident)
E   (The other workers' errors are in this exception's `raised`, and on stderr.)
1 failed
~~~

## Why

In the changed src/gru/section.py, nc.tensor waits for da 2 and dv 3 before mlp.turn_back writes the transposes of gxT into banks 5 and 7. drive.store_all raises da 2 with the nc.scalar copy of block 3 out of bank 5, and dv 3 with the nc.vector copy of block 4 out of bank 7. The changed kernel passed; without the dv 3 wait it failed with PsumBankConflict on bank 7, between a transpose and that vector copy. The runs do not isolate da 2, the placement of gb_row or the later sends of y_g.

In these runs, turn_back into bank 7 failed without a wait for the vector's copy of block 4 and passed with it, and the source before the change, whose turn_back wrote bank 4, passed too.

Read before the verdict: src/pe/plan.py:1-80, src/pe/load.py:1-60, src/common/stream.py:1-60, src/gru/section.py:1-80, src/common/arena.py:1-80, src/gru/drive.py:1-75, src/lumina/plan.py:1-80.
